# Will this change to a Trainium2 kernel pass its check?

The kernel runs 3 model parts in a row (amd135, samvit, qwen05) on the 8 cores of one Trainium2 chip. It is written with Tile and Bass and kept as a source tree under src/, which a build step joins into one file. The check builds it, runs it in the instruction-level simulator with the race detector on, and compares the outputs with a reference. The source before the change passes.

## The change

~~~diff
--- a/src/amd135/attention.py
+++ b/src/amd135/attention.py
@@ -59,12 +59,12 @@
         softmax.normalize(self.env, mix[:], self.o[j][:], st[:, 4:7], st[:, 8:11])
         flat = mix[:].rearrange("p h e -> p (h e)")
         self.talk.send(0, lambda r: [(SETS[r % 2][j], mixed[:, n * (r // 2) : n * (r // 2 + 1)], flat)], WIDE, last=j == 0)
-def run(env, l, window):
+def run(env, l, meanwhile):
     mixed = env.arena[f"a{l}.mixed"]
     with env.exchange.open([mixed], sems=1) as talk:
         t = Attention(env, l, talk)
         t.scores(0, 1)
-        env.stream.open(window, t.first)
+        meanwhile(t.first)
         t.low(0), t.low(1)
         t.scores(2)
         t.low(2)
--- a/src/amd135/ffn.py
+++ b/src/amd135/ffn.py
@@ -6,7 +6,7 @@
 from src.common.order import alternate
 from src.common.routes import WHOLE
 ORDER = ((OWN, 0), (OTHER, 0), (OTHER, 1), (OWN, 1))
-def run(env, l, xb):
+def run(env, l, xb, window):
     a, pre = env.arena, f"a{l}."
     hT, st = [a[f"{pre}h{i}T"] for i in range(2)], [a[f"{pre}fst{i}"] for i in range(2)]
     hidT = [a[f"{pre}hid{i}T"] for i in range(2)]
@@ -19,15 +19,17 @@
         ffn.share(talk, 1, st[OWN][:, 0:2], st[OTHER][:, 0:2])
         talk.wait(0, WHOLE, [hT[OTHER][:]])
         talk.wait(1, WHOLE, [st[OTHER][:]])
+        ps = {}
         for k, (who, g) in enumerate(ORDER):
-            ps = []
             for i, n in enumerate(("gate", "up")):
-                ps.append(a.banks(f"{pre}ps_{n}", 2 * ((k + 1) % 2) + i, [P, HALF], F32))
-                project(env, ps[i], hT[who], [env.stream.get(f"{pre}w_{n}{g}")])
+                ps[n] = a.banks(f"{pre}ps_{n}", 2 * ((k + 1) % 2) + i, [P, HALF], F32)
+                first = project(env, ps[n], hT[who], [env.stream.get(f"{pre}w_{n}{g}")])
+                if k == 1 and i == 0:
+                    env.stream.open(window, first)
                 if i == 0 and k:
                     _fold(env, pre, k - 1, hidT)
-            ffn.gated(env, ps[0][:], ps[1][:], a[f"{pre}silu{k % 2}"][:], a[f"{pre}hid{k % 2}"][:], st[who][:, 1:2])
-        env.stream.free(*(f"{pre}w_{n}{g}" for n in ("gate", "up") for g in range(GROUPS)))
+            ffn.gated(env, ps["gate"][:], ps["up"][:], a[f"{pre}silu{k % 2}"][:], a[f"{pre}hid{k % 2}"][:], st[who][:, 1:2])
+        env.stream.free(*(f"{pre}w_{n}{g}" for g in range(GROUPS) for n in ("gate", "up")))
         weights = [env.stream.get(f"{pre}w_down{g}") for g in range(GROUPS)]
         last = lambda: _fold(env, pre, len(ORDER) - 1, hidT)
         ffn.finish(env, talk, 2, pre[:-1], xb, hidT, weights, (6, 2), last)
--- a/src/amd135/loads.py
+++ b/src/amd135/loads.py
@@ -1,7 +1,7 @@
 from src.amd135.config import GROUPS, KEY
 from src.common.matmul import HALF
 from src.common.stream import matrix
-ATTENTION, MERGE = 43, 62
+START, ATTENTION, MERGE, HIDDEN = 14, 28, 7, 42
 def loads(env, l):
     w = lambda n: env.ins[f"{KEY}_w_{n}"][l]
     some = lambda n, ap: matrix(f"a{l}.w_{n}", ap)
--- a/src/amd135/merge.py
+++ b/src/amd135/merge.py
@@ -5,10 +5,10 @@
 def run(env, l, window):
     a, pre = env.arena, f"a{l}."
     mixT = a[pre + "mixT"]
-    transpose_halves(env, pre + "psM", (4, 5), a[pre + "mixed"], mixT, CHUNKS)
+    first = transpose_halves(env, pre + "psM", (4, 5), a[pre + "mixed"], mixT, CHUNKS)
+    env.stream.open(window, first)
     ps = a.banks(pre + "ps_o", 0, [P, D], F32)
-    first = project(env, ps, mixT, [env.stream.get(pre + "w_o")])
+    project(env, ps, mixT, [env.stream.get(pre + "w_o")])
     env.stream.free(pre + "w_o")
-    env.stream.open(window, first)
     env.residual.rounded(ps[:], a[pre + "xm"][:], env.dve)
 
--- a/src/amd135/qkv.py
+++ b/src/amd135/qkv.py
@@ -3,15 +3,15 @@
 from src.common.env import ACT, BF16, CORES, F32, P
 from src.common.matmul import project
 from src.common.routes import PAIR, QUAD
-def run(env, l, meanwhile=None):
+def run(env, l, window, meanwhile):
     a, pre = env.arena, f"a{l}."
     kT, v, qT = a[pre + "kT"], a[pre + "v"], a[pre + "qT"]
     xb, hT = a[pre + "xb"], a[pre + "hT"]
     with env.exchange.open([kT, v, qT], sems=3) as talk:
-        norm.rms_features(env, pre + "psT", xb, hT, lambda c: env.columns["a"].col("g_a", l * CHUNKS + c), (6, 7))
+        first = norm.rms_features(env, pre + "psT", xb, hT, lambda c: env.columns["a"].col("g_a", l * CHUNKS + c), (6, 7))
+        env.stream.open(window, first)
         env.residual.settle()
-        if meanwhile:
-            meanwhile(env)
+        meanwhile()
         scale = norm.rms_scale(env, xb[:], a[pre + "junk"][:], a[pre + "stats"], EPS)
         ps = {n: _project(env, l, n, hT, bank) for n, bank in (("q", 0), ("k", 2), ("v", 4))}
         for n in "qk":
--- a/src/common/ffn.py
+++ b/src/common/ffn.py
@@ -20,7 +20,7 @@
 def share(talk, sem, mine, theirs, last=False):
     talk.send(sem, lambda r: [(r ^ 1, theirs, mine)], WHOLE, last=last)
 def down(env, pre, hidT, weights, bank):
-    out = env.arena.banks(f"{pre}.ps_down", bank, [P, weights[0].shape[1] * weights[0].shape[3]], F32)
+    out = env.arena.banks(f"{pre}.ps_down", bank, [P, weights[0].shape[2]], F32)
     project(env, out, hidT, weights)
     return out
 def finish(env, talk, sem, pre, xb, hidT, weights, banks, last):
--- a/src/common/matmul.py
+++ b/src/common/matmul.py
@@ -5,14 +5,7 @@
 def column_groups(width):
     return [(c, min(c + HALF, width)) for c in range(0, width, HALF)]
 def project(env, ps, hT, weights):
-    n, first = weights[0].shape[3], None
-    for lo, hi in column_groups(weights[0].shape[1] * n):
-        pairs, c = [], 0
-        for w in weights:
-            for k in range(w.shape[2]):
-                pairs.append((hT[:, c, :], w[:, lo // n : hi // n, k, :]))
-                c += 1
-        m = accumulate(env, ps[:, lo:hi], pairs)
-        first = first or m
-    return first
+    chunks = [(w, k) for w in weights for k in range(w.shape[1])]
+    cols = column_groups(weights[0].shape[2])
+    return [accumulate(env, ps[:, lo:hi], [(hT[:, c, :], w[:, k, lo:hi]) for c, (w, k) in enumerate(chunks)]) for lo, hi in cols][0]
 
--- a/src/common/norm.py
+++ b/src/common/norm.py
@@ -2,7 +2,7 @@
 from src.common.root import inverse_root
 from src.common.transpose import transpose_affine
 def rms_features(env, name, xb, hT, gain, banks):
-    transpose_affine(env, name, banks, xb, hT, gain, None, xb.shape[1] // 128)
+    return transpose_affine(env, name, banks, xb, hT, gain, None, xb.shape[1] // 128)
 def rms_scale(env, xb, junk, stats, eps):
     env.act.activation(junk, xb, ACT.Square, scale=xb.shape[1] ** -0.5, accum_out=stats[:, 0:1])
     inverse_root(env, stats[:, 1:2], stats[:, 0:1], eps)
@@ -17,6 +17,6 @@
     env.dve.bn_aggr(out=st[:, 0:2], in_=st[:, 2:14])
     inverse_root(env, st[:, 14:15], st[:, 1:2], eps)
     env.dve.tensor_scalar(out=xn[:], in0=x[:], scalar1=st[:, 0:1], scalar2=st[:, 14:15], op0=ALU.subtract, op1=ALU.mult)
-    transpose_affine(env, f"{pre}.psT", banks, xn, hT, gain, bias, d // 128)
-    return hT
+    first = transpose_affine(env, f"{pre}.psT", banks, xn, hT, gain, bias, d // 128)
+    return hT, first
 
--- a/src/common/rows.py
+++ b/src/common/rows.py
@@ -2,7 +2,7 @@
     c = 0
     for tile, ap in vectors:
         n = tile.shape[1]
-        env.sp.dma_start(out=row[:, c : c + n], in_=ap.unsqueeze(0))
+        env.pool.dma_start(out=row[:, c : c + n], in_=ap.unsqueeze(0))
         c += n
 def repeat(env, row, tiles):
     c = 0
--- a/src/common/stream.py
+++ b/src/common/stream.py
@@ -4,11 +4,6 @@
 from src.common.order import after
 DEPTH = 8
 LANDED = 16
-BLOCK = 256
-def matrix(name, w, n=BLOCK):
-    blocks, chunks = w.shape[1] // n, w.shape[0] // P
-    source = [((slice(None), b), w[:, b * n : (b + 1) * n].rearrange("(c p) n -> p c n", p=P)) for b in range(blocks)]
-    return Load(name, (P, blocks, chunks, n), source)
 @dataclass(frozen=True)
 class Load:
     name: str
@@ -21,6 +16,8 @@
         for d in self.shape[1:]:
             n *= d
         return -(-n // 32) * 32
+def matrix(name, w):
+    return Load(name, (P, w.shape[0] // P, w.shape[1]), w.rearrange("(c p) n -> p c n", p=P))
 class Stream:
     def __init__(self, env, base, size):
         self.env, self.base, self.size = env, base, size
--- a/src/common/transpose.py
+++ b/src/common/transpose.py
@@ -2,23 +2,25 @@
 from src.common.order import copy_on
 def blocks_to_psum(env, name, bank, src, blocks):
     ps = env.arena.banks(name, bank, [P, len(blocks), P], BF16)
-    for i, c in enumerate(blocks):
-        env.pe.transpose(ps[:, i, :], src[:, c * P : (c + 1) * P], env.consts.ident[:])
-    return ps
+    return ps, [env.pe.transpose(ps[:, i, :], src[:, c * P : (c + 1) * P], env.consts.ident[:]) for i, c in enumerate(blocks)][0]
 def transpose_plain(env, name, bank, src, dst, n, engine):
-    ps = blocks_to_psum(env, name, bank, src, range(n))
+    ps, _ = blocks_to_psum(env, name, bank, src, range(n))
     copy_on(env, engine, dst, ps[:])
 def transpose_halves(env, name, banks, src, dst, n):
+    firsts = []
     for bank, engine, blocks in zip(banks, ("act", "dve"), (range(n // 2), range(n // 2, n))):
-        ps = blocks_to_psum(env, name, bank, src, blocks)
+        ps, first = blocks_to_psum(env, name, bank, src, blocks)
         copy_on(env, engine, dst[:, blocks.start : blocks.stop, :], ps[:])
+        firsts.append(first)
+    return firsts[0]
 def transpose_affine(env, name, banks, src, dst, gain, bias, n):
     halves = (range(n // 2), range(n // 2, n))
-    ps = [blocks_to_psum(env, name, bank, src, blocks) for bank, blocks in zip(banks, halves)]
+    ps, firsts = zip(*(blocks_to_psum(env, name, bank, src, blocks) for bank, blocks in zip(banks, halves)))
     for i in range(n // 2):
         c = halves[0][i]
         env.act.activation(dst[:, c, :], ps[0][:, i, :], ACT.Identity, scale=gain(c), bias=bias(c) if bias else 0.0)
         c = halves[1][i]
         op1 = dict(scalar2=bias(c), op1=ALU.add) if bias else dict(scalar2=None)
         env.dve.tensor_scalar(out=dst[:, c, :], in0=ps[1][:, i, :], scalar1=gain(c), op0=ALU.mult, **op1)
+    return firsts[0]
 
--- a/src/qwen05/inputs.py
+++ b/src/qwen05/inputs.py
@@ -2,7 +2,7 @@
 from src.common.root import inverse_root
 from src.common.routes import PAIR
 from src.qwen05.config import CHUNKS, D, EPS, MINE, OLD, SEQS
-def run(env):
+def run(env, meanwhile):
     a = env.arena
     xs, x2, y = a["q.xs"], a["q.x2"], a["s.y"]
     ps = a.banks("q.psX", 0, [P, OLD // P, SEQS], F32)
@@ -12,6 +12,7 @@
         env.dve.tensor_copy(out=xs[:, :, : CHUNKS - 1, :], in_=ps[:].rearrange("p c (r b) -> p r c b", b=MINE))
         env.dve.tensor_copy(out=xs[:, :, CHUNKS - 1, :], in_=ps[:, 0, :].rearrange("p (r b) -> p r b", b=MINE))
         talk.send(0, lambda r: [(to, x2[:], xs[:, to]) for to in range(CORES)] if r == 0 else [])
+        meanwhile()
         talk.wait(0, PAIR, [x2[:]])
     env.dve.tensor_copy(out=a["q.x2f"][:], in_=x2[:])
 def scales(env, x, sq, tokens, st):
--- a/src/qwen05/plan.py
+++ b/src/qwen05/plan.py
@@ -11,7 +11,7 @@
         b("kraw", (P, MINE, KV, BLOCKS * E), BF16, CACHED, "s.qkv"),
         b("v", (P, MINE, KV, BLOCKS * E), BF16, CACHED, "q.attn"),
         b("kT", (P, MINE, PAST), BF16, "s.qkv", "q.attn"),
-        b("wq", (P, CHUNKS, G, KV * E), BF16, "s.ffn", "q.qkv"),
+        b("wq", (P, CHUNKS, G, KV * E), BF16, "q.in", "q.qkv"),
         b("pick", (P, SEQS), BF16, LOADED, "q.in"),
         b("turn", (P, P), BF16, LOADED, "q.qkv"),
         b("mine", (P, MINE), F32, LOADED, "q.attn"),
--- a/src/qwen05/setup.py
+++ b/src/qwen05/setup.py
@@ -1,7 +1,7 @@
 from src.common.columns import Columns, vector_rows
 from src.common.env import ALU, BF16, P
 from src.common.order import alternate, copy_on
-from src.qwen05.config import BLOCKS, E, KEY, KV, MINE, SEQS
+from src.qwen05.config import BLOCKS, CHUNKS, E, KEY, KV, MINE, SEQS
 def inputs(env):
     a, pool, ins = env.arena, env.pool, env.ins
     named = lambda n: ins[f"{KEY}_{n}"]
@@ -9,7 +9,7 @@
     vectors.append(("b_qk", named("b_q").rearrange("(k g e) -> g k e", k=KV, e=E)))
     vectors.append(("b_k", vector_rows(named("b_k"))))
     vectors += [(n, named(n).partition_broadcast(4).rearrange("r a e -> a r e")) for n in ("cos", "sin")]
-    env.columns["q"] = Columns(env, "q", vectors, env.sp)
+    env.columns["q"] = Columns(env, "q", vectors, env.pool)
     pick, turn, mine = a["q.pick"], a["q.turn"], a["q.mine"]
     pool.memset(pick[:], 0.0)
     pool.affine_select(out=pick[:], in_=pick[:], compare_op=ALU.not_equal, fill=1.0, base=-1, pattern=[[-2, SEQS]], channel_multiplier=1)
@@ -25,12 +25,14 @@
         pool.memset(mine[64 * b : 64 * b + 64, b : b + 1], 1.0)
     pool.memset(a["q.qT"][:], 0.0)
     pool.memset(a["q.parts"][:], 0.0)
-    env.sp.dma_start(out=a["q.b_v"][:], in_=env.ins[f"{KEY}_b_v"].partition_broadcast(MINE))
-def pair_heads(env, c):
-    src = env.stream.get("q.w_q")[:, c, :].rearrange("p (k g e) -> p k g e", k=KV, e=E)
-    dst = env.arena["q.wq"][:, c].rearrange("p g (k e) -> p k g e", k=KV)
-    for k in range(KV):
-        env.dve.tensor_copy(out=dst[:, k], in_=src[:, k])
+    env.pool.dma_start(out=a["q.b_v"][:], in_=env.ins[f"{KEY}_b_v"].partition_broadcast(MINE))
+def pair_heads(env):
+    for c in range(CHUNKS):
+        src = env.stream.get("q.w_q")[:, c, :].rearrange("p (k g e) -> p k g e", k=KV, e=E)
+        dst = env.arena["q.wq"][:, c].rearrange("p g (k e) -> p k g e", k=KV)
+        for k in range(KV):
+            env.dve.tensor_copy(out=dst[:, k], in_=src[:, k])
+    env.stream.free("q.w_q")
 def turn_cache(env):
     a = env.arena
     raw, kT = env.stream.get("q.kraw"), a["q.kT"]
--- a/src/samvit/attention.py
+++ b/src/samvit/attention.py
@@ -42,11 +42,11 @@
         for i in range(2):
             h = 2 * p + i
             accumulate(self.env, self.o[:, h, :], [(pT[:, 2 * i + b, :], self.v[b][:, h * E : (h + 1) * E]) for b in range(2)])
-def run(env, window):
+def run(env, meanwhile):
     st, mixed = env.arena["s.ast"], env.arena["s.mixed"]
     t = Attention(env)
     t.scores(0)
-    env.stream.open(window, t.first)
+    meanwhile(t.first)
     t.scores(1)
     t.low(0)
     t.probs(0)
--- a/src/samvit/ffn.py
+++ b/src/samvit/ffn.py
@@ -6,7 +6,7 @@
 from src.common.routes import WHOLE
 from src.samvit.config import EPS, GROUPS
 ORDER = ((OWN, 0), (OWN, 1), (OTHER, 0), (OTHER, 1), (OTHER, 2), (OWN, 2))
-def run(env, xb, meanwhile):
+def run(env, xb, window):
     a = env.arena
     col = lambda n: lambda c: env.columns["s"].col(n, c)
     hT, hidT = [a["s.n2.hT"], a["s.other.hT"]], [a[f"s.hid{i}T"] for i in range(2)]
@@ -18,12 +18,13 @@
         talk.wait(0, WHOLE, [hT[OTHER][:]])
         for k, (who, g) in enumerate(ORDER):
             ps = a.banks("s.ps_up", k % 4, [P, HALF], F32)
-            project(env, ps, hT[who], [env.stream.get(f"s.w_up{g}")])
+            first = project(env, ps, hT[who], [env.stream.get(f"s.w_up{g}")])
+            if (who, g) == (OTHER, 0):
+                env.stream.open(window, first)
             bias = a["s.b_up"][:, g * HALF : (g + 1) * HALF]
             ffn.biased_gelu(env, ps[:], bias, a[f"s.pre{k % 2}"][:], a[f"s.hid{k % 2}"][:])
             if k:
                 _fold(env, k - 1, hidT)
-            meanwhile(k)
         env.stream.free(*(f"s.w_up{g}" for g in range(GROUPS)))
         weights = [env.stream.get(f"s.w_down{g}") for g in range(GROUPS)]
         ffn.finish(env, talk, 1, "s", xb, hidT, weights, (6, 2), lambda: _fold(env, len(ORDER) - 1, hidT))
--- a/src/samvit/loads.py
+++ b/src/samvit/loads.py
@@ -3,7 +3,7 @@
 from src.common.matmul import HALF
 from src.common.stream import Load, matrix
 from src.samvit.config import GROUPS, HEADS, KEY, RANGE
-ATTENTION, MERGE = 41, 62
+START, ATTENTION, MERGE, HIDDEN = 14, 22, 7, 44
 def loads(env):
     w = lambda n: env.ins[f"{KEY}_w_{n}"]
     some = lambda n, ap: matrix(f"s.w_{n}", ap)
@@ -15,6 +15,6 @@
     table, out = env.ins[f"{KEY}_pos_bias"], []
     for i, n in enumerate(("before", "near", "after")):
         ap = bass.AP(tensor=table.tensor, offset=RANGE + P * (i - 1) - (P - 1), ap=[[1, P], [table.shape[1], HEADS], [1, P]])
-        out.append(Load(f"s.{n}", (P, HEADS, P), ap, home=f"s.{n}"))
+        out.append((f"s.{n}", ap))
     return out
 
--- a/src/samvit/merge.py
+++ b/src/samvit/merge.py
@@ -5,10 +5,10 @@
 def run(env, window):
     a = env.arena
     mixT = a["s.mixT"]
-    transpose_halves(env, "s.psM", (4, 5), a["s.mixed"], mixT, CHUNKS)
+    first = transpose_halves(env, "s.psM", (4, 5), a["s.mixed"], mixT, CHUNKS)
+    env.stream.open(window, first)
     ps = a.banks("s.ps_o", 0, [P, D], F32)
-    first = project(env, ps, mixT, [env.stream.get("s.w_o")])
+    project(env, ps, mixT, [env.stream.get("s.w_o")])
     env.stream.free("s.w_o")
-    env.stream.open(window, first)
     env.residual.add(ps[:])
 
--- a/src/samvit/plan.py
+++ b/src/samvit/plan.py
@@ -3,7 +3,7 @@
 from src.common.env import BF16, CORES, F32, P
 from src.samvit.config import CHUNKS, D, FH, HEADS
 STAGES = ["s.qkv", "s.attn", "s.merge", "s.ffn"]
-LOADED, TURNED = "a0.ffn", "a1.qkv"
+LOADED, TURNED = "a0.attn", "a1.qkv"
 def buffers():
     b = lambda n, shape, dtype, first, last=None: Buf("s." + n, shape, dtype, first, last or first)
     qkv, attn, merge, ffn = STAGES
@@ -12,7 +12,7 @@
         b("b_rows", (1, 5 * D + FH), BF16, LOADED),
         *(b(f"b_{n}", (P, D), BF16, LOADED, last) for n, last in (("q", qkv), ("k", qkv), ("v", qkv), ("o", merge), ("down", ffn))),
         b("b_up", (P, FH), BF16, LOADED, ffn),
-        *(b(n, (P, HEADS, P), BF16, "a0.merge", TURNED) for n in ("before", "near", "after")),
+        *(b(n, (P, HEADS, P), BF16, "setup", TURNED) for n in ("before", "near", "after")),
         b("flips", (P, 3, P), BF16, LOADED, TURNED),
         b("bias", (P, HEADS, 2, P), BF16, TURNED, attn),
         b("y", (P, D), BF16, ffn, "q.out"),
--- a/src/samvit/qkv.py
+++ b/src/samvit/qkv.py
@@ -4,13 +4,14 @@
 from src.common.routes import WHOLE
 from src.common.transpose import transpose_plain
 from src.samvit.config import CHUNKS, D, EPS
-def run(env, xb, meanwhile):
+def run(env, xb, window, meanwhile):
     a, x = env.arena, env.arena["x"]
     col = lambda n: lambda c: env.columns["s"].col(n, c)
     kT, v = (a["s.kT0"], a["s.kT1"]), (a["s.v0"], a["s.v1"])
     env.columns["s"].turn(5)
     with env.exchange.open([kT[1], v[1]], sems=2) as talk:
-        hT = norm.ln_features(env, "s.n1", xb, col("g_a"), col("b_a"), EPS, (6, 7))
+        hT, first = norm.ln_features(env, "s.n1", xb, col("g_a"), col("b_a"), EPS, (6, 7))
+        env.stream.open(window, first)
         env.residual.restart(xb[:])
         env.residual.settle()
         ps = {n: _project(env, n, hT, bank) for n, bank in (("k", 0), ("v", 2))}
--- a/src/samvit/setup.py
+++ b/src/samvit/setup.py
@@ -3,10 +3,14 @@
 from src.common.env import ALU, F32, P
 from src.common.matmul import accumulate
 from src.common.order import alternate, copy_on
+from src.samvit import loads
 from src.samvit.config import HEADS, KEY, SCALE
+def tables(env):
+    for name, ap in loads.tables(env):
+        env.pool.dma_start(out=env.arena[name][:], in_=ap)
 def inputs(env):
     names = ("g_a", "b_a", "g_m", "b_m")
-    env.columns["s"] = Columns(env, "s", [(n, vector_rows(env.ins[f"{KEY}_{n}"])) for n in names], env.sp)
+    env.columns["s"] = Columns(env, "s", [(n, vector_rows(env.ins[f"{KEY}_{n}"])) for n in names], env.pool)
     rows.load(env, env.arena["s.b_rows"], [(env.arena[f"s.b_{n}"], env.ins[f"{KEY}_b_{n}"]) for n in ("k", "v", "q", "o", "up", "down")])
     flips = env.arena["s.flips"]
     env.pool.memset(flips[:], 0.0)
@@ -21,7 +25,7 @@
     rows.repeat(env, env.arena["s.b_rows"], [env.arena[f"s.b_{n}"] for n in ("k", "v", "q", "o", "up", "down")])
 def position_bias(env):
     a = env.arena
-    flips, tables = a["s.flips"], [env.stream.get(f"s.{n}") for n in ("before", "near", "after")]
+    flips, tables = a["s.flips"], [a[f"s.{n}"] for n in ("before", "near", "after")]
     for g in range(0, HEADS, 4):
         heads = slice(g, g + 4)
         for k, terms in enumerate((((1, 0),), ((0, 1), (2, 2)))):
--- a/src/schedule.py
+++ b/src/schedule.py
@@ -40,7 +40,7 @@
     first, second = (amd_loads.loads(env, l) for l in range(LAYERS))
     k_cache, v_cache = qwen_loads.cache(env)
     sam, qwen = sam_loads.loads(env), qwen_loads.loads(env)
-    env.stream.add([*first, *sam_loads.tables(env), *second[:8], k_cache, *second[8:], v_cache, *sam[:7], qwen[0], *sam[7:], *qwen[1:]])
+    env.stream.add([*first, *second, *sam[:2], k_cache, *sam[2:], *qwen[:3], v_cache, *qwen[3:]])
 def run(env):
     a = env.arena
     env.sp.dma_start(out=a["a0.xb"][:], in_=env.ins["amd135_x"])
@@ -53,25 +53,41 @@
     amd_setup.tables(env)
     env.residual = Residual(env, a["x"])
     env.residual.restart(a["a0.xb"][:])
-    for l, out in enumerate((a["a1.xb"], a["a.y"])):
-        amd_qkv.run(env, l, sam_setup.repeat_rows if l else amd_setup.masks)
-        if l:
-            sam_setup.position_bias(env)
-        amd_attention.run(env, l, amd_loads.ATTENTION)
-        amd_merge.run(env, l, amd_loads.MERGE)
-        if not l:
-            sam_setup.inputs(env)
-        else:
-            qwen_setup.inputs(env)
-        amd_ffn.run(env, l, out)
-    sam_qkv.run(env, a["a.y"], lambda: qwen_setup.turn_cache(env))
-    sam_attention.run(env, sam_loads.ATTENTION)
+    amd_layer(env, 0, a["a1.xb"], first_extras)
+    amd_layer(env, 1, a["a.y"], second_extras)
+    sam_layer(env)
+    qwen_layer(env)
+def first_extras(env, stage):
+    if stage == "sends":
+        sam_setup.tables(env)
+        amd_setup.masks(env)
+    elif stage == "attention":
+        sam_setup.inputs(env)
+def second_extras(env, stage):
+    if stage == "arrivals":
+        sam_setup.position_bias(env)
+    elif stage == "attention":
+        sam_setup.repeat_rows(env)
+        qwen_setup.inputs(env)
+def amd_layer(env, l, out, extras):
+    def attending(first):
+        env.stream.open(amd_loads.ATTENTION, first)
+        extras(env, "attention")
+    amd_qkv.run(env, l, amd_loads.START if l else 0, lambda: extras(env, "sends"))
+    extras(env, "arrivals")
+    amd_attention.run(env, l, attending)
+    amd_merge.run(env, l, amd_loads.MERGE)
+    amd_ffn.run(env, l, out, amd_loads.HIDDEN)
+def sam_layer(env):
+    a = env.arena
+    sam_qkv.run(env, a["a.y"], sam_loads.START, lambda: qwen_setup.turn_cache(env))
+    sam_attention.run(env, lambda first: env.stream.open(sam_loads.ATTENTION, first))
     handover.rows_to_root(env, a["a.y"], a["a.yall"], env.outs[0])
     sam_merge.run(env, sam_loads.MERGE)
-    sam_ffn.run(env, a["s.y"], lambda k: qwen_setup.pair_heads(env, k))
-    qwen_setup.pair_heads(env, 6)
-    env.stream.free("q.w_q")
-    qwen_inputs.run(env)
+    sam_ffn.run(env, a["s.y"], sam_loads.HIDDEN)
+def qwen_layer(env):
+    a = env.arena
+    qwen_inputs.run(env, lambda: qwen_setup.pair_heads(env))
     env.stream.open(100)
     handover.rows_to_root(env, a["s.y"], a["s.yall"], env.outs[1])
     qwen_qkv.run(env)
~~~

## Review

The diff changes weight layout to chunk-major, and moves small loads from the SP queue to the Pool queue. How does Stream place a load, gate it on a window, and count its semaphores?

~~~text
$ cat -n src/common/stream.py | sed -n '1,76p'
1	from collections import deque
2	from dataclasses import dataclass
3	from src.common.env import BF16, P
4	from src.common.order import after
5	DEPTH = 8
6	LANDED = 16
7	BLOCK = 256
8	def matrix(name, w, n=BLOCK):
9	    blocks, chunks = w.shape[1] // n, w.shape[0] // P
10	    source = [((slice(None), b), w[:, b * n : (b + 1) * n].rearrange("(c p) n -> p c n", p=P)) for b in range(blocks)]
11	    return Load(name, (P, blocks, chunks, n), source)
12	@dataclass(frozen=True)
13	class Load:
14	    name: str
15	    shape: tuple
16	    source: object
17	    home: str = None
18	    @property
19	    def bytes(self):
20	        n = 2
21	        for d in self.shape[1:]:
22	            n *= d
23	        return -(-n // 32) * 32
24	class Stream:
25	    def __init__(self, env, base, size):
26	        self.env, self.base, self.size = env, base, size
27	        self.sems = [env.tc.alloc_semaphore(f"load{i}") for i in range(DEPTH)]
28	        self.waiting = deque()
29	        self.held = deque()
30	        self.released = set()
31	        self.tiles = {}
32	        self.head = self.count = 0
33	    def add(self, loads):
34	        self.waiting.extend(loads)
35	    def _fits(self, n):
36	        if not self.held:
37	            return 0
38	        tail, head = self.held[0][1], self.head
39	        if head > tail:
40	            if head + n <= self.size:
41	                return head
42	            return 0 if n <= tail else None
43	        return head if head + n <= tail else None
44	    def open(self, budget, gate=None):
45	        left = budget * 1024
46	        while self.waiting and self.waiting[0].bytes <= left:
47	            load = self.waiting[0]
48	            if load.home:
49	                tile = self.env.arena[load.home]
50	            else:
51	                start = self._fits(load.bytes)
52	                if start is None:
53	                    break
54	                tile = self.env.arena.at(load.name, load.shape, BF16, self.base + start)
55	                self.head = start + load.bytes
56	                self.held.append((load.name, start, self.head))
57	            self.waiting.popleft()
58	            self._start(load, tile, gate)
59	            self.tiles[load.name] = tile
60	            left -= load.bytes
61	    def _start(self, load, tile, gate):
62	        env, sem = self.env, self.sems[self.count % DEPTH]
63	        self.count += 1
64	        pieces = load.source if isinstance(load.source, list) else [(slice(None), load.source)]
65	        with env.tc.tile_critical(name=f"load{self.count}", done={(sem, LANDED * len(pieces)): [tile[:]]}):
66	            if gate is not None:
67	                after(env, env.tc.active_crit_inst, gate, "the stream is closed until here")
68	            for part, source in pieces:
69	                env.sp.dma_start(out=tile[part], in_=source).then_inc(sem, LANDED)
70	    def get(self, name):
71	        assert name in self.tiles, f"{name} is not loaded yet: the ring holds {[h[0] for h in self.held]}, next {self.waiting[0].name}"
72	        return self.tiles[name]
73	    def free(self, *names):
74	        self.released.update(names)
75	        while self.held and self.held[0][0] in self.released:
76	            self.held.popleft()
~~~

In what order do the stages run before the change, how is the memory map built, and which Stream base and size are given?

~~~text
$ cat -n src/schedule.py | sed -n '1,80p'
1	from src.amd135 import attention as amd_attention
2	from src.amd135 import ffn as amd_ffn
3	from src.amd135 import loads as amd_loads
4	from src.amd135 import merge as amd_merge
5	from src.amd135 import plan as amd_plan
6	from src.amd135 import qkv as amd_qkv
7	from src.amd135 import setup as amd_setup
8	from src.amd135.config import D, LAYERS
9	from src.common import consts, handover, root
10	from src.common.arena import Arena, Buf
11	from src.common.env import ENG, F32, P
12	from src.common.exchange import Exchange
13	from src.common.residual import Residual
14	from src.common.stream import Stream
15	from src.qwen05 import attention as qwen_attention
16	from src.qwen05 import ffn as qwen_ffn
17	from src.qwen05 import inputs as qwen_inputs
18	from src.qwen05 import loads as qwen_loads
19	from src.qwen05 import merge as qwen_merge
20	from src.qwen05 import output as qwen_output
21	from src.qwen05 import plan as qwen_plan
22	from src.qwen05 import qkv as qwen_qkv
23	from src.qwen05 import setup as qwen_setup
24	from src.samvit import attention as sam_attention
25	from src.samvit import ffn as sam_ffn
26	from src.samvit import loads as sam_loads
27	from src.samvit import merge as sam_merge
28	from src.samvit import plan as sam_plan
29	from src.samvit import qkv as sam_qkv
30	from src.samvit import setup as sam_setup
31	STAGES = ["setup", *amd_plan.STAGES, *sam_plan.STAGES, *qwen_plan.STAGES]
32	LIMIT = 206 * 1024
33	BY_HAND = {ENG.PE, ENG.Activation, ENG.DVE, ENG.SP, ENG.Pool}
34	def prepare(env, sbuf, psum):
35	    bufs = [Buf("x", (P, D), F32, "setup", "s.ffn"), *consts.buffers(STAGES[-1]), *root.buffers("setup", STAGES[-1])]
36	    bufs += [*amd_plan.buffers(), *sam_plan.buffers(), *qwen_plan.buffers()]
37	    env.arena = a = Arena(sbuf, psum, bufs, STAGES, LIMIT)
38	    env.stream = Stream(env, a.top, LIMIT - a.top)
39	    env.exchange = Exchange(env)
40	    first, second = (amd_loads.loads(env, l) for l in range(LAYERS))
41	    k_cache, v_cache = qwen_loads.cache(env)
42	    sam, qwen = sam_loads.loads(env), qwen_loads.loads(env)
43	    env.stream.add([*first, *sam_loads.tables(env), *second[:8], k_cache, *second[8:], v_cache, *sam[:7], qwen[0], *sam[7:], *qwen[1:]])
44	def run(env):
45	    a = env.arena
46	    env.sp.dma_start(out=a["a0.xb"][:], in_=env.ins["amd135_x"])
47	    amd_setup.inputs(env)
48	    env.consts = consts.Consts(env)
49	    env.stream.open(28)
50	    env.rank_on_sp = env.sp.partition_id()
51	    env.consts.parity(env)
52	    env.columns["a"].turn(5)
53	    amd_setup.tables(env)
54	    env.residual = Residual(env, a["x"])
55	    env.residual.restart(a["a0.xb"][:])
56	    for l, out in enumerate((a["a1.xb"], a["a.y"])):
57	        amd_qkv.run(env, l, sam_setup.repeat_rows if l else amd_setup.masks)
58	        if l:
59	            sam_setup.position_bias(env)
60	        amd_attention.run(env, l, amd_loads.ATTENTION)
61	        amd_merge.run(env, l, amd_loads.MERGE)
62	        if not l:
63	            sam_setup.inputs(env)
64	        else:
65	            qwen_setup.inputs(env)
66	        amd_ffn.run(env, l, out)
67	    sam_qkv.run(env, a["a.y"], lambda: qwen_setup.turn_cache(env))
68	    sam_attention.run(env, sam_loads.ATTENTION)
69	    handover.rows_to_root(env, a["a.y"], a["a.yall"], env.outs[0])
70	    sam_merge.run(env, sam_loads.MERGE)
71	    sam_ffn.run(env, a["s.y"], lambda k: qwen_setup.pair_heads(env, k))
72	    qwen_setup.pair_heads(env, 6)
73	    env.stream.free("q.w_q")
74	    qwen_inputs.run(env)
75	    env.stream.open(100)
76	    handover.rows_to_root(env, a["s.y"], a["s.yall"], env.outs[1])
77	    qwen_qkv.run(env)
78	    qwen_attention.run(env)
79	    qwen_merge.run(env)
80	    qwen_ffn.run(env)
~~~

How does the arena in src/common/arena.py place a Buf by its first and last stage, and how are banks handed out?

~~~text
$ cat -n src/common/arena.py | sed -n '1,52p'
1	from dataclasses import dataclass
2	from src.common.env import BANK, BF16
3	ALIGN = 32
4	SLACK = 1
5	@dataclass(frozen=True)
6	class Buf:
7	    name: str
8	    shape: tuple
9	    dtype: object
10	    first: str
11	    last: str
12	    @property
13	    def bytes(self):
14	        n = 2 if self.dtype == BF16 else 4
15	        for d in self.shape[1:]:
16	            n *= d
17	        return -(-n // ALIGN) * ALIGN
18	def place(bufs, stages):
19	    at = {s: i for i, s in enumerate(stages)}
20	    done, offsets = [], {}
21	    for b in sorted(bufs, key=lambda b: -b.bytes):
22	        lo, hi = at[b.first], at[b.last] + SLACK
23	        assert lo <= hi, b
24	        alive = sorted((offsets[o.name], o.bytes) for o in done if at[o.first] <= hi and lo <= at[o.last] + SLACK)
25	        start = 0
26	        for o, size in alive:
27	            if start + b.bytes <= o:
28	                break
29	            start = max(start, o + size)
30	        assert b.name not in offsets, b.name
31	        offsets[b.name] = start
32	        done.append(b)
33	    return offsets, max(offsets[b.name] + b.bytes for b in bufs)
34	class Arena:
35	    def __init__(self, sbuf, psum, bufs, stages, limit):
36	        self.sbuf, self.psum = sbuf, psum
37	        self.bufs = {b.name: b for b in bufs}
38	        self.offsets, self.top = place(bufs, stages)
39	        self.limit = limit
40	        self.tiles = {}
41	        self.count = 0
42	    def __getitem__(self, name):
43	        if name not in self.tiles:
44	            b = self.bufs[name]
45	            self.tiles[name] = self.sbuf.tile(list(b.shape), b.dtype, name=name.replace(".", "_"), offset=self.offsets[name])
46	        return self.tiles[name]
47	    def at(self, name, shape, dtype, offset):
48	        assert offset >= self.top, (name, offset, self.top)
49	        return self.sbuf.tile(list(shape), dtype, name=name.replace(".", "_"), offset=offset)
50	    def banks(self, name, first, shape, dtype):
51	        self.count += 1
52	        return self.psum.tile(list(shape), dtype, name=f"{name.replace('.', '_')}_{self.count}", offset=first * BANK)
~~~

src/common/arena.py lines 22 to 31 let Bufs share bytes once their stages, plus one stage of slack, are apart, and tiles are made at first use. Which amd135 Bufs exist, with which shapes, first and last stages, so that sharing of bytes with samvit Bufs can be computed?

~~~text
$ cat -n src/amd135/plan.py | sed -n '1,49p'
1	from src.amd135.config import CHUNKS, D, FH, LAYERS, MINE
2	from src.common import columns
3	from src.common.arena import Buf
4	from src.common.env import BF16, CORES, F32, P
5	STAGES = [f"a{l}.{s}" for l in range(LAYERS) for s in ("qkv", "attn", "merge", "ffn")]
6	def buffers():
7	    out = [
8	        *columns.buffers("a", "setup", "setup", "a1.ffn"),
9	        Buf("a.cos", (P, 64), BF16, "setup", "a1.qkv"),
10	        Buf("a.sin", (P, 64), BF16, "setup", "a1.qkv"),
11	        *(Buf(f"a.{n}0", (P, 32), BF16, "setup", "setup") for n in ("cos", "sin")),
12	        Buf("a.gap", (P, 256), F32, "setup", "setup"),
13	        Buf("a.mask", (P, 2, 1024), BF16, "setup", "a1.attn"),
14	        Buf("a.y", (P, D), BF16, "a1.ffn", "s.attn"),
15	        Buf("a.yall", (P, CORES, D), BF16, "a1.ffn", "s.attn"),
16	    ]
17	    for l in range(LAYERS):
18	        a, qkv, attn, merge, ffn = f"a{l}.", f"a{l}.qkv", f"a{l}.attn", f"a{l}.merge", f"a{l}.ffn"
19	        b = lambda n, shape, dtype, first, last=None: Buf(a + n, shape, dtype, first, last or first)
20	        before = f"a{l - 1}.ffn" if l else "setup"
21	        out += [
22	            b("xb", (P, D), BF16, before, qkv),
23	            b("hT", (P, CHUNKS, P), BF16, qkv),
24	            b("junk", (P, D), BF16, qkv, ffn),
25	            b("stats", (P, 16), F32, qkv),
26	            *(b(f"{v}.{t}", (P, D), BF16, qkv) for v in "kq" for t in ("sb", "t1", "t2", "rot")),
27	            b("v.sb", (P, D), BF16, qkv, attn),
28	            b("kTs", (P, 4, 2, P), BF16, qkv, attn),
29	            b("qTs", (P, 4, 2, P), BF16, qkv, attn),
30	            b("kT", (P, CORES, 2, P), BF16, qkv, attn),
31	            b("qT", (P, 4, 2, P), BF16, qkv, attn),
32	            b("v", (P, CORES, MINE * 64), BF16, qkv, attn),
33	            b("ast", (P, 64), F32, attn),
34	            *(b(f"low{i}", (P, 1024), F32, attn) for i in range(3)),
35	            *(b(f"probs{i}", (P, 1024), BF16, attn) for i in range(2)),
36	            *(b(f"pT{i}", (P, 8, P), BF16, attn) for i in range(2)),
37	            *(b(f"mix{j}", (P, MINE, 64), BF16, attn, merge) for j in range(4)),
38	            b("mixed", (P, D), BF16, attn, merge),
39	            b("mixT", (P, CHUNKS, P), BF16, merge),
40	            b("xm", (P, D), BF16, merge, ffn),
41	            *(b(f"h{i}T", (P, CHUNKS, P), BF16, ffn) for i in range(2)),
42	            *(b(f"fst{i}", (P, 16), F32, ffn) for i in range(2)),
43	            *(b(f"hid{i}T", (P, FH // P, P), BF16, ffn) for i in range(2)),
44	            *(b(f"silu{i}", (P, 512), BF16, ffn) for i in range(2)),
45	            *(b(f"hid{i}", (P, 512), BF16, ffn) for i in range(2)),
46	            b("there", (P, D), F32, ffn),
47	            b("back", (P, D), F32, ffn, f"a{l + 1}.qkv" if l + 1 < LAYERS else "s.qkv"),
48	        ]
49	    return out
~~~

The Stream code places loads by bytes and refuses a get of a load that has not started. Which constants in the config files fix the shapes, and which loads in the loads files follow?

~~~text
$ grep -rnE '^[A-Z_, ]+ = |def buffers|Buf\(|matrix\(|Load\(|some\(|return|GROUPS' src
src/main.py:3:ALL, PAIR = ("core_a", "core_b", "hbm"), "hbm"
src/main.py:10:    return spec
src/qwen05/config.py:1:KEY = "qwen05"
src/qwen05/config.py:2:D, CHUNKS = 896, 7
src/qwen05/config.py:3:OLD = 768
src/qwen05/config.py:4:SEQS, MINE = 16, 2
src/qwen05/config.py:5:KV, G, E = 2, 7, 64
src/qwen05/config.py:6:PAST, BLOCKS = 2048, 16
src/qwen05/config.py:7:F, FC = 608, 5
src/qwen05/config.py:8:EPS = 1e-6
src/qwen05/config.py:9:SCALE = 0.125
src/qwen05/config.py:11:    return min(128, F - 128 * fc)
src/qwen05/config.py:13:    return slice(32 * (KV * b + k), 32 * (KV * b + k) + 32)
src/qwen05/config.py:15:    return slice(64 * k, 64 * k + 64)
src/qwen05/inputs.py:26:    return sums
src/qwen05/plan.py:5:LOADED, CACHED = "a1.qkv", "a1.merge"
src/qwen05/plan.py:6:STAGES = ["q.in", "q.qkv", "q.attn", "q.merge", "q.ffn", "q.out"]
src/qwen05/plan.py:7:def buffers():
src/qwen05/plan.py:8:    b = lambda n, shape, dtype, first, last=None: Buf("q." + n, shape, dtype, first, last or first)
src/qwen05/plan.py:9:    return [
src/qwen05/attention.py:3:COMBOS = [(b, k) for b in range(MINE) for k in range(KV)]
src/qwen05/attention.py:4:HALF = 512
src/qwen05/ffn.py:12:    gain = env.columns["q"].some("g_m", CHUNKS)
src/qwen05/loads.py:7:    out = [Load(f"q.w_{n}", (P, CHUNKS, w(n).shape[1]), rows(w(n))) for n in ("q", "k", "v")]
src/qwen05/loads.py:10:    out.append(Load("q.w_o", (P, G, D), halves))
src/qwen05/loads.py:11:    out += [Load(f"q.w_{n}", (P, CHUNKS, F), rows(w(n))) for n in ("gate", "up")]
src/qwen05/loads.py:13:    out.append(Load("q.w_down", (P, FC - 1, D), rows(d[:whole, :])))
src/qwen05/loads.py:14:    out.append(Load("q.w_rest", (F - whole, 1, D), d[whole:, :].unsqueeze(1)))
src/qwen05/loads.py:15:    return out
src/qwen05/loads.py:20:        out.append(Load(n, (P, MINE, KV, BLOCKS * E), ap, home=n))
src/qwen05/loads.py:21:    return out
src/qwen05/qkv.py:10:    gain = env.columns["q"].some("g_a", CHUNKS)
src/qwen05/qkv.py:20:    bias = env.columns["q"].some("b_qk", G + 1)
src/samvit/config.py:1:KEY = "samvit"
src/samvit/config.py:2:D, CHUNKS = 768, 6
src/samvit/config.py:3:HEADS, E = 12, 64
src/samvit/config.py:4:FH = 1536
src/samvit/config.py:5:GROUPS = FH // 512
src/samvit/config.py:6:EPS = 1e-6
src/samvit/config.py:7:SCALE = 0.125
(192 lines in all)
~~~

Under the arena rule s.b_rows (samvit/plan.py line 12) will live from a0.attn plus slack, yet its reader moves to a1.attn: an open hazard. Which amd135 loads are queued, with which order and bytes?

~~~text
$ cat -n src/amd135/loads.py | sed -n '1,11p'
1	from src.amd135.config import GROUPS, KEY
2	from src.common.matmul import HALF
3	from src.common.stream import matrix
4	ATTENTION, MERGE = 43, 62
5	def loads(env, l):
6	    w = lambda n: env.ins[f"{KEY}_w_{n}"][l]
7	    some = lambda n, ap: matrix(f"a{l}.w_{n}", ap)
8	    group = lambda g: slice(g * HALF, (g + 1) * HALF)
9	    out = [some(n, w(n)) for n in ("q", "k", "v", "o")]
10	    out += [some(f"{n}{g}", w(n)[:, group(g)]) for g in range(GROUPS) for n in ("gate", "up")]
11	    return out + [some(f"down{g}", w("down")[group(g), :]) for g in range(GROUPS)]
~~~

The change moves rows.load to env.pool and moves rows.repeat from a1.qkv to a1.attn. Which tile does rows.repeat read, and by which engines, so that the life of s.b_rows can be judged?

~~~text
$ cat -n src/common/rows.py | sed -n '1,12p'
1	def load(env, row, vectors):
2	    c = 0
3	    for tile, ap in vectors:
4	        n = tile.shape[1]
5	        env.sp.dma_start(out=row[:, c : c + n], in_=ap.unsqueeze(0))
6	        c += n
7	def repeat(env, row, tiles):
8	    c = 0
9	    for tile in tiles:
10	        n = tile.shape[1]
11	        env.pool.partition_broadcast(tile[:], row[:, c : c + n])
12	        c += n
~~~

Placement shows s.b_rows and a1.kT may both get offset 0: their stages are 2 to 3 and 5 to 7 with slack. Which documentation pages describe pool.tile with an offset and its effect on older tiles?

~~~text
$ grep -rnE 'tile\([^)]*offset=|same bytes|manual_schedule|placed tile' docs
(library or docs, not printed)
~~~

The grep pointed to docs/trainium-docs/programming-models/02-tile.md lines 48 to 62 for tile offsets and lines 184 to 194 for hand order. What does the first range say of a read of an older tile after a newer one was written?

~~~text
$ cat -n docs/trainium-docs/programming-models/02-tile.md | sed -n '46,70p'
(library or docs, not printed)
~~~

02-tile.md line 48 says that, for a tile placed by offset, the first write is held back until earlier-written tiles that overlap it are no longer used; line 62 names one case that ends the compile in a deadlock, a single instruction reading one tile and writing another that shares its bytes. How does src/common/exchange.py claim and write the receiving tiles such as a1.kT, which sets the first writer of its bytes?

~~~text
$ cat -n src/common/exchange.py | sed -n '1,59p'
1	from contextlib import contextmanager
2	from concourse import bass
3	from src.common.env import CORES, P
4	from src.common.routes import PAIR, arms, engines
5	GROUP = [list(range(CORES))]
6	PORT = 4
7	TARGETS = 4
8	def transfers(rank, to, lanes, dst, src, end):
9	    if src.shape[0] != P:
10	        return [bass.RemoteDMATransfer(dma_engine_mask=sum(1 << e for e in lanes), srcs=[bass.Src(src)], dsts=[end(dst)])]
11	    out, rows = [], P // len(lanes)
12	    for i, e in enumerate(lanes):
13	        pieces = []
14	        for k in range(rows // PORT):
15	            first = rows * i + PORT * ((k + rank + to) % (rows // PORT))
16	            group = slice(first, first + PORT)
17	            pieces.append(([bass.Src(src[group])], [end(dst[group])]))
18	        out.append(bass.RemoteDMATransfer(dma_engine_mask=1 << e, pieces=pieces))
19	    return out
20	class Talk:
21	    def __init__(self, env, cc, sems):
22	        self.env, self.cc = env, cc
23	        self.arrive, self.local = cc.sems[:sems], cc.sems[sems]
24	        self.reading = {r: (0, []) for r in range(CORES)}
25	    def send(self, sem, moves, width=PAIR, arrivals=None, acquire=(), last=True):
26	        after = {}
27	        for rank, places in arms(self.env):
28	            out = [self._transfers(sem, rank, to, places[to], width, dst, src) for to, dst, src in moves(rank)]
29	            count, sources = self.reading[rank]
30	            for k in range(0, len(out), TARGETS):
31	                self.cc.remote_dma_fused([t for ts in out[k : k + TARGETS] for t in ts], local_sem=self.local)
32	            count += width * len(out)
33	            sources = sources + [src for _, _, src in moves(rank)]
34	            if not out:
35	                self.cc.wait_entry_barrier(synchronizes=list(self.cc.shared_outs))
36	            if last and count:
37	                self.cc.wait_inc(self.local, count, acquire_for_writing=sources, block_collective=True)
38	            if arrivals and arrivals(rank):
39	                self.wait(sem, arrivals(rank) * width, acquire)
40	            after[rank] = (count, sources)
41	        self.reading = after
42	    def _transfers(self, sem, rank, to, at, width, dst, src):
43	        end = lambda ap: bass.Dst(ap, rid=at.rid, pnc=at.pnc, write_sem=self.arrive[sem].sem)
44	        return transfers(rank, to, engines(rank, to, width), dst, src, end)
45	    def gather(self, sem, dst, src, pattern):
46	        cc = self.cc
47	        n = cc.remote_dma_broadcast_einops(dst, src, remote_sem=self.arrive[sem], repeat=pattern, local_sem=self.local)
48	        cc.wait_inc(self.local, self.env.pool.remote_dma_broadcast_local_sem_inc, acquire_for_writing=[src], block_collective=True)
49	        self.wait(sem, n, [dst])
50	    def wait(self, sem, n, acquire):
51	        self.cc.wait_inc(self.arrive[sem], n, acquire=acquire)
52	class Exchange:
53	    def __init__(self, env):
54	        self.env = env
55	    @contextmanager
56	    def open(self, outs, sems):
57	        args = dict(replica_groups=GROUP, sems=sems + 1, shared_outs=[o[:] for o in outs], alternate_barrier_sems=True)
58	        with self.env.tc.collective(**args) as cc:
59	            yield Talk(self.env, cc, sems)
~~~

Exchange line 57 claims a1.kT. rows.py line 11 puts the reader of s.b_rows on Pool. Which lines of lib/concourse/tile.py tie the collective's barrier and waits to the gpsimd (Pool) engine?

~~~text
$ grep -rnE 'def (collective|wait_inc|wait_entry_barrier|remote_dma_fused)|nc\.gpsimd\.(wait|remote|sem)|gpsimd.*(barrier|collective)|(barrier|collective).*(gpsimd|Pool)' lib/concourse/tile.py
(library or docs, not printed)
~~~

02-tile.md lines 184 to 194 cover hand order for the engines listed in schedule.py line 33. What does that section say of waits that the written order of an engine cannot meet?

~~~text
$ cat -n docs/trainium-docs/programming-models/02-tile.md | sed -n '180,215p'
(library or docs, not printed)
~~~

The last range answered: in a manual schedule, on an engine listed there, the compile stops with a deadlock when an instruction's pool slot can be freed by nothing but an instruction written after it on its own engine. By tile.py line 605, the ready signal and the transfers of a collective go out on the Pool queue. Does the check on the changed kernel stop in that way?

## Verdict

1. The change writes s.b_rows in a0.attn and moves its reader, repeat_rows (samvit/setup.py line 21), from a1.qkv to a1.attn. LOADED becomes a0.attn, and samvit/plan.py line 12 gives b_rows no later last stage.
2. Before, a0.ffn plus one stage of slack (arena.py line 22) reached the reader in a1.qkv. Now the reservation ends at a0.merge.
3. Placement by size: s.b_rows (5376 x 2 = 10752 bytes) gets offset 0. a1.kT (8 x 2 x 128 x 2 = 4096 bytes, a1.qkv to a1.attn) no longer conflicts with it, and a1.kT also gets offset 0.
4. Tile makes a1.kT's first write wait for the last use of b_rows. qkv.py line 10 opens the collective with kT, whose ready signal and transfers are on the Pool queue; partition_broadcast (rows.py line 11) stands later on Pool, which schedule.py line 33 orders by hand. Pool waits for itself; the build refuses that as a deadlock.
5. Stream order: before each printed get the windows 28, 28, 7, 42, then 14, 28, 7, 42, cover the amd135 loads by bytes. Ring space was not computed and stays open.
6. Software DMA counts on Pool and PSUM banks stay open, and weigh less than step 4.

Forecast: deadlock.

## The check

~~~text
tile_stack_amd135_samvit_qwen05.py: 46 modules, 1498 lines
E   concourse.bass_interp.DeadlockException: Deadlock detected!
E   Tile a0_hid0T_2027 (needed by I-2376, InstTensorCopy from src/common/order.py:9) is waiting for a slot of tag 'offset=7168 bytes=2048 bufs=1 align_bytes=32' of pool 'arena' (bufs=1); live tiles on the bytes of that tag's free slots: s_b_rows_1112.
E   If tiles on the same bytes must be live at the same time, give one of them other bytes, for example with offset= or a larger ring window.
Core 0 deadlocked waiting for tile slot a0_hid0T_2027 (space=SB, bytes=262144, tag=Some("offset=7168 bytes=2048 bufs=1 align_bytes=32_arena_95")) in I-2376
(cores stuck: [0]; every core's waits and its program are in check.log)
1 failed
~~~

## Finding the cause

The message names a0.hid0T at offset 7168, inside the 10752 bytes of s.b_rows, and s.b_rows as still live. Which lines of src/ now write a hid tile, turn the s columns and call repeat_rows and inputs?

~~~text
$ grep -rnE 'hidT|repeat_rows|\.turn\(|sam_setup\.|_extras|LOADED|TURNED' src
src/qwen05/setup.py:47:    env.columns["q"].turn(3)
src/qwen05/plan.py:5:LOADED, CACHED = "a1.qkv", "a1.merge"
src/qwen05/plan.py:10:        *columns.buffers("q", LOADED, "s.qkv", "q.out"),
src/qwen05/plan.py:15:        b("pick", (P, SEQS), BF16, LOADED, "q.in"),
src/qwen05/plan.py:16:        b("turn", (P, P), BF16, LOADED, "q.qkv"),
src/qwen05/plan.py:17:        b("mine", (P, MINE), F32, LOADED, "q.attn"),
src/qwen05/plan.py:18:        b("b_v", (MINE, P), BF16, LOADED, "q.qkv"),
src/qwen05/plan.py:28:        b("qT", (P, MINE, 32), BF16, LOADED, "q.attn"),
src/qwen05/plan.py:40:        b("hidT", (P, FC, SEQS), BF16, "q.ffn"),
src/qwen05/plan.py:42:        b("parts", (P, CORES, CHUNKS * SEQS), F32, LOADED, "q.out"),
src/qwen05/ffn.py:8:    x, hf, hT, hidT, part = a["q.xall"], a["q.hf"], a["q.hallT"], a["q.hidT"], a["q.part"]
src/qwen05/ffn.py:26:        ffn.gated(env, ps["gate"][at], ps["up"][at], a["q.silu"][at], hidT[at])
src/qwen05/ffn.py:31:        pairs = [(whole[:, fc, cols], hidT[:, fc, :]) for fc in range(FC - 1)]
src/qwen05/ffn.py:32:        pairs.append((rest[:, 0, cols], hidT[: rows_of(FC - 1), FC - 1, :]))
src/samvit/setup.py:24:def repeat_rows(env):
src/samvit/plan.py:6:LOADED, TURNED = "a0.attn", "a1.qkv"
src/samvit/plan.py:11:        *columns.buffers("s", LOADED, TURNED, ffn),
src/samvit/plan.py:12:        b("b_rows", (1, 5 * D + FH), BF16, LOADED),
src/samvit/plan.py:13:        *(b(f"b_{n}", (P, D), BF16, LOADED, last) for n, last in (("q", qkv), ("k", qkv), ("v", qkv), ("o", merge), ("down", ffn))),
src/samvit/plan.py:14:        b("b_up", (P, FH), BF16, LOADED, ffn),
src/samvit/plan.py:15:        *(b(n, (P, HEADS, P), BF16, "setup", TURNED) for n in ("before", "near", "after")),
src/samvit/plan.py:16:        b("flips", (P, 3, P), BF16, LOADED, TURNED),
src/samvit/plan.py:17:        b("bias", (P, HEADS, 2, P), BF16, TURNED, attn),
src/samvit/attention.py:55:        t.turn(p)
src/samvit/ffn.py:12:    hT, hidT = [a["s.n2.hT"], a["s.other.hT"]], [a[f"s.hid{i}T"] for i in range(2)]
src/samvit/ffn.py:27:                _fold(env, k - 1, hidT)
src/samvit/ffn.py:30:        ffn.finish(env, talk, 1, "s", xb, hidT, weights, (6, 2), lambda: _fold(env, len(ORDER) - 1, hidT))
src/samvit/ffn.py:32:def _fold(env, k, hidT):
src/samvit/ffn.py:34:    ffn.fold_group(env, "s", g, env.arena[f"s.hid{k % 2}"], hidT[who], 4 + k % 2, alternate(k, "dve", "act"))
src/samvit/qkv.py:11:    env.columns["s"].turn(5)
src/schedule.py:52:    env.columns["a"].turn(5)
src/schedule.py:56:    amd_layer(env, 0, a["a1.xb"], first_extras)
src/schedule.py:57:    amd_layer(env, 1, a["a.y"], second_extras)
src/schedule.py:60:def first_extras(env, stage):
src/schedule.py:62:        sam_setup.tables(env)
src/schedule.py:65:        sam_setup.inputs(env)
src/schedule.py:66:def second_extras(env, stage):
src/schedule.py:68:        sam_setup.position_bias(env)
src/schedule.py:70:        sam_setup.repeat_rows(env)
src/common/ffn.py:17:def fold_group(env, pre, g, hid, hidT, bank, engine):
(64 lines in all)
~~~

The short message lists one stuck core and one live tile. Which further lines of check.log say what the Pool queue and the other engines wait for at that point?

~~~text
$ grep -rnE 's_b_rows|a0_hid0T|s_rows|waiting for|Pool.*(wait|block|head)' check.log
2:Core 0, ins I-2386, InstActivation from src/common/ffn.py:12 deadlocked waiting for instruction I-2376, InstTensorCopy from src/common/order.py:9 to start in instruction I-2386
3:Core 0, ins I-2387, InstTensorScalarPtr from src/common/ffn.py:13 deadlocked waiting for instruction I-2386, InstActivation from src/common/ffn.py:12 to complete in instruction I-2387
4:Core 0, ins I-2396, InstMatmult from src/common/transpose.py:5 deadlocked waiting for instruction I-2387, InstTensorScalarPtr from src/common/ffn.py:13 to complete in instruction I-2396
5:Core 0, ins I-2397, InstMatmult from src/common/transpose.py:5 deadlocked waiting for instruction I-2387, InstTensorScalarPtr from src/common/ffn.py:13 to complete in instruction I-2397
6:Core 0, ins I-2397, InstMatmult from src/common/transpose.py:5 deadlocked waiting for instruction I-2396, InstMatmult from src/common/transpose.py:5 to start in instruction I-2397
7:Core 0, ins I-2398, InstMatmult from src/common/transpose.py:5 deadlocked waiting for instruction I-2387, InstTensorScalarPtr from src/common/ffn.py:13 to complete in instruction I-2398
8:Core 0, ins I-2398, InstMatmult from src/common/transpose.py:5 deadlocked waiting for instruction I-2397, InstMatmult from src/common/transpose.py:5 to start in instruction I-2398
9:Core 0, ins I-2398, InstMatmult from src/common/transpose.py:5 deadlocked waiting for instruction I-2396, InstMatmult from src/common/transpose.py:5 to start in instruction I-2398
10:Core 0, ins I-2399, InstMatmult from src/common/transpose.py:5 deadlocked waiting for instruction I-2387, InstTensorScalarPtr from src/common/ffn.py:13 to complete in instruction I-2399
11:Core 0, ins I-2399, InstMatmult from src/common/transpose.py:5 deadlocked waiting for instruction I-2397, InstMatmult from src/common/transpose.py:5 to start in instruction I-2399
12:Core 0, ins I-2399, InstMatmult from src/common/transpose.py:5 deadlocked waiting for instruction I-2398, InstMatmult from src/common/transpose.py:5 to start in instruction I-2399
13:Core 0, ins I-2399, InstMatmult from src/common/transpose.py:5 deadlocked waiting for instruction I-2396, InstMatmult from src/common/transpose.py:5 to start in instruction I-2399
14:Core 0, ins I-2400, InstTensorCopy from src/common/order.py:10 deadlocked waiting for instruction I-2397, InstMatmult from src/common/transpose.py:5 to complete in instruction I-2400
15:Core 0, ins I-2400, InstTensorCopy from src/common/order.py:10 deadlocked waiting for instruction I-2399, InstMatmult from src/common/transpose.py:5 to complete in instruction I-2400
16:Core 0, ins I-2400, InstTensorCopy from src/common/order.py:10 deadlocked waiting for instruction I-2396, InstMatmult from src/common/transpose.py:5 to complete in instruction I-2400
17:Core 0, ins I-2400, InstTensorCopy from src/common/order.py:10 deadlocked waiting for instruction I-2398, InstMatmult from src/common/transpose.py:5 to complete in instruction I-2400
[cut]
~~~

The writer of the blocked tile stands in order.py line 9 by the message. How does src/amd135/ffn.py, after the change, reach that copy, and does anything there stand ahead of repeat_rows on Pool?

~~~text
$ cat -n src/amd135/ffn.py | sed -n '1,39p'
1	from src.amd135.config import CHUNKS, EPS, GROUPS
2	from src.common import ffn, norm
3	from src.common.env import F32, P
4	from src.common.ffn import OTHER, OWN
5	from src.common.matmul import HALF, project
6	from src.common.order import alternate
7	from src.common.routes import WHOLE
8	ORDER = ((OWN, 0), (OTHER, 0), (OTHER, 1), (OWN, 1))
9	def run(env, l, xb, window):
10	    a, pre = env.arena, f"a{l}."
11	    hT, st = [a[f"{pre}h{i}T"] for i in range(2)], [a[f"{pre}fst{i}"] for i in range(2)]
12	    hidT = [a[f"{pre}hid{i}T"] for i in range(2)]
13	    xm, back = a[pre + "xm"], a[pre + "back"]
14	    with env.exchange.open([hT[OTHER], st[OTHER], back], sems=3) as talk:
15	        norm.rms_features(env, pre + "psT", xm, hT[OWN], lambda c: env.columns["a"].col("g_m", l * CHUNKS + c), (4, 5))
16	        ffn.share(talk, 0, hT[OWN][:], hT[OTHER][:])
17	        env.residual.settle()
18	        norm.rms_scale(env, xm[:], a[pre + "junk"][:], st[OWN], EPS)
19	        ffn.share(talk, 1, st[OWN][:, 0:2], st[OTHER][:, 0:2])
20	        talk.wait(0, WHOLE, [hT[OTHER][:]])
21	        talk.wait(1, WHOLE, [st[OTHER][:]])
22	        ps = {}
23	        for k, (who, g) in enumerate(ORDER):
24	            for i, n in enumerate(("gate", "up")):
25	                ps[n] = a.banks(f"{pre}ps_{n}", 2 * ((k + 1) % 2) + i, [P, HALF], F32)
26	                first = project(env, ps[n], hT[who], [env.stream.get(f"{pre}w_{n}{g}")])
27	                if k == 1 and i == 0:
28	                    env.stream.open(window, first)
29	                if i == 0 and k:
30	                    _fold(env, pre, k - 1, hidT)
31	            ffn.gated(env, ps["gate"][:], ps["up"][:], a[f"{pre}silu{k % 2}"][:], a[f"{pre}hid{k % 2}"][:], st[who][:, 1:2])
32	        env.stream.free(*(f"{pre}w_{n}{g}" for g in range(GROUPS) for n in ("gate", "up")))
33	        weights = [env.stream.get(f"{pre}w_down{g}") for g in range(GROUPS)]
34	        last = lambda: _fold(env, pre, len(ORDER) - 1, hidT)
35	        ffn.finish(env, talk, 2, pre[:-1], xb, hidT, weights, (6, 2), last)
36	        env.stream.free(*(f"{pre}w_down{g}" for g in range(GROUPS)))
37	def _fold(env, pre, k, hidT):
38	    who, g = ORDER[k]
39	    ffn.fold_group(env, pre[:-1], g, env.arena[f"{pre}hid{k % 2}"], hidT[who], 4 + k % 2, alternate(k, "act", "dve"))
~~~

The log answered that ACT, PE and DVE queue up in a0.ffn behind the copy into a0.hid0T, and the listing of amd135/ffn.py shows that it reaches that copy in _fold. Does a longer reservation of s.b_rows let the build finish?

The build stops because a0.hid0T, placed at byte 7168 for 2048 bytes, cannot be written while s.b_rows is live on those bytes. The change starts s.b_rows in a0.attn (LOADED in samvit/plan.py line 6) and calls its reader repeat_rows in a1.attn (schedule.py line 70), but plan.py line 12 still ends the reservation with LOADED. With one stage of slack the bytes count as free after a0.merge, so arena.py's place gives them to a0.hid0T in a0.ffn. Tile makes the first write of a0.hid0T (_fold, amd135/ffn.py line 30) wait for the last use of s.b_rows. That use is written a layer later on Pool, behind work of the same layer that waits for this copy, and the hand order forbids moving it ahead. The waits form a cycle.

~~~diff
--- a/src/samvit/plan.py
+++ b/src/samvit/plan.py
@@ -9,7 +9,7 @@
     qkv, attn, merge, ffn = STAGES
     return [
         *columns.buffers("s", LOADED, TURNED, ffn),
-        b("b_rows", (1, 5 * D + FH), BF16, LOADED),
+        b("b_rows", (1, 5 * D + FH), BF16, LOADED, "a1.attn"),
         *(b(f"b_{n}", (P, D), BF16, LOADED, last) for n, last in (("q", qkv), ("k", qkv), ("v", qkv), ("o", merge), ("down", ffn))),
         b("b_up", (P, FH), BF16, LOADED, ffn),
         *(b(n, (P, HEADS, P), BF16, "setup", TURNED) for n in ("before", "near", "after")),
~~~

The cycle on s.b_rows should be gone, and the check likely passes. The new placement moves other tiles, and s.rows, which samvit/qkv.py line 11 turns after its planned end a1.qkv, is the likeliest to cause a second stop.

~~~text
tile_stack_amd135_samvit_qwen05.py: 46 modules, 1498 lines
Relative error of output 0 in the simulator: 6.338e-03
Relative error of output 1 in the simulator: 7.984e-03
Relative error of output 2 in the simulator: 8.566e-03
1 passed
~~~

## Why

The change wrote s.b_rows in a0.attn and moved its reader, repeat_rows, to a1.attn, but src/samvit/plan.py line 12 still ended the reservation with LOADED, now a0.attn. With arena.py's one stage of slack, its bytes counted as free after a0.merge. The build stopped with a0.hid0T, 2048 bytes at offset 7168, waiting for a slot while s.b_rows was live there. ACT, PE and DVE waited behind that copy; that Pool's later repeat_rows did too follows from the code's order, not from a printed wait. Step 4 had named a1.kT; the build named a0.hid0T, and the runs do not show whether a1.kT would also block. Ending the reservation at a1.attn was the only further edit, and the check passed. In these versions, the build stopped where s.b_rows was read beyond its planned last stage plus slack, and held where its reader lay within them.

Read before the verdict: src/common/stream.py:1-76, src/schedule.py:1-80, src/common/arena.py:1-52, src/amd135/plan.py:1-49, src/amd135/loads.py:1-11, src/common/rows.py:1-12, docs/trainium-docs/programming-models/02-tile.md:46-70, src/common/exchange.py:1-59, docs/trainium-docs/programming-models/02-tile.md:180-215.
